# Will this change to a Trainium2 kernel pass its check?

The kernel runs 3 model parts in a row (pe, gru, lumina) on the 8 cores of one Trainium2 chip. It is written with Tile and Bass and kept as a source tree under src/, which a build step joins into one file. The check builds it, runs it in the instruction-level simulator with the race detector on, and compares the outputs with a reference. The source before the change passes.

## The change

~~~diff
--- a/src/common/vectors.py
+++ b/src/common/vectors.py
@@ -33,7 +33,7 @@
     flat = ap[:, :].flatten() if len(ap.shape) == 2 else ap[:]
     return flat.rearrange("(r p) -> r p", p=P)
 def load_early(k, batch):
-    sb, ins, engine = k.sb, k.ins, k.nc.scalar
+    sb, ins, engine = k.sb, k.ins, k.nc.gpsimd
     batch.load(engine, sb.v_ga[:, :], ins["pe_g_a"][:].rearrange("(p c) -> p c", c=8))
     batch.load(engine, sb.v_ba[:, :], ins["pe_b_a"][:].rearrange("(p c) -> p c", c=8))
     for i, name in enumerate(("pe_b_q", "pe_b_k", "pe_b_v")):
--- a/src/pe/attention.py
+++ b/src/pe/attention.py
@@ -5,7 +5,7 @@
 BANKS_MAX, BANKS_SCORE, BANKS_OUT, BANKS_EARLY = banks.of("max")[::2], banks.of("score"), banks.of("out"), banks.of("tile")
 JOBS = [(j, h) for j in range(len(CHUNKS)) for h in range(2)]
 LEAD = 1
-EARLY = 2
+EARLY = 1
 LATER = (1, 3)
 class State:
     def __init__(self, k):
@@ -89,9 +89,9 @@
     maxes = s.maxes
     units = [unit for job in JOBS for unit in units_of(job)]
     later = {}
-    for _ in range(5):
+    for call in p.beside:
         maxes.pop(0)()
-    p.rest()
+        call()
     for _ in range(LEAD):
         maxes.pop(0)()
     for i in range(len(units) + 2 + LATER[-1]):
@@ -101,7 +101,7 @@
             maxes.pop(0)()
         if 2 <= i < len(units) + 2:
             job, t, tiles = units[i - 2]
-            k.pe.after(k.dve, p.values[2] if t + tiles > 8 else None)
+            k.pe.after(k.dve, p.values[min((t + tiles - 1) // 4, 2)])
             value(k, s, job, t, tiles)
             if t + tiles == TILES:
                 later[i + LATER[0]] = lambda job=job: invert(k, s, job)
--- a/src/pe/first.py
+++ b/src/pe/first.py
@@ -1,12 +1,14 @@
-from src.common import banks, rope, tables
+from src.common import banks, rope
+from src.common.warm import warm
 from src.pe import attention, norm, project
 from src.pe.config import CHUNKS, TILES, by_block
 IDLE = {0: 10, 1: 3, 2: 3, 3: 3}
-def blank(k):
-    nc, sb = k.nc, k.sb
-    k.pool.chain(nc.gpsimd.memset(sb.pe_va[:, :, 64:192], 1.0))
-    k.pool.chain(nc.gpsimd.memset(sb.pe_qa[64:128, :, :], 0.0))
-    return k.pool.chain(nc.gpsimd.memset(sb.pe_ka[64:128, :, :], 1.0))
+def blank(k, i):
+    sb, j, h = k.sb, i // 2 % 2, i % 2
+    cols = slice(640 * j, 640 * j + 640)
+    part, value = ((sb.pe_qa[64:128, h, cols], 0.0), (sb.pe_ka[64:128, h, cols], 1.0), (sb.pe_va[:, 5 * h : 5 * h + 5, 64:192], 1.0))[i // 4]
+    k.pool.after(k.pool, k.pool.n)
+    return k.pool.chain(k.nc.gpsimd.memset(part, value))
 class First:
     def __init__(self, k, loads):
         self.k, self.loads, self.n, self.p = k, loads, norm.Norm(), project.Chunks()
@@ -15,6 +17,7 @@
         for t in tiles:
             norm.stats(self.k, self.n, t, self.loads.x[t])
             norm.rows(self.k, self.n, t)
+            self.p.blank = blank(self.k, t)
     def scale(self, t):
         norm.scale(self.k, self.n, t)
     def turn(self, t):
@@ -27,8 +30,8 @@
         self.k.pe.after(self.k.dve, self.scaled)
     def product(self, i, which):
         project.product(self.k, self.p, i, CHUNKS[i], which)
-    def value_product(self, i):
-        self.marks[i] = project.value_product(self.k, self.p, i, CHUNKS[i])
+    def value_product(self, i, *tiles):
+        self.marks[i] = project.value_product(self.k, self.p, i, CHUNKS[i], tiles)
     def values(self, i):
         project.values(self.k, self.p, i, CHUNKS[i], self.marks[i], self.bias)
     def spread(self, i):
@@ -41,8 +44,6 @@
         project.turn(self.k, self.p, i, CHUNKS[i], self.tables[i], which, line or self.k.act, bank)
 def run(k, loads):
     f = First(k, loads)
-    f.p.blank = blank(k)
-    tables.use(k, tables.GATES)
     loads.consts.done(k.pe)
     f.stats(0, 1)
     for t in range(3):
@@ -56,6 +57,7 @@
     f.fold()
     f.spread(0)
     f.turn(4)
+    warm(k, project.BANK_SPARE, 5)
     f.scale(5)
     f.stats(6)
     f.ready(0)
@@ -70,41 +72,40 @@
     f.stats(8)
     f.scale(7)
     f.turn(7)
-    f.value_product(0)
+    f.value_product(0, 0, 1, 2, 3)
     f.table(1)
     f.stats(9)
     f.spread(2)
     f.scale(8)
     f.turn(8)
+    f.scale(9)
+    f.rotate(0, 1)
     f.ready(1)
     f.product(1, 1)
-    f.scale(9)
     f.turn(9)
-    f.rotate(0, 1)
     f.rotate(0, 0, line=k.dve)
+    f.product(1, 0)
     f.values(0)
-    f.product(1, 0)
     f.table(2)
     f.rotate(1, 1)
     s = attention.begin(k, f.p, f.n)
     s.early(k, 2)
     f.ready(2)
     f.product(2, 1)
-    s.early(k, 2)
+    f.rotate(1, 0)
+    s.early(k, 1)
+    f.product(2, 0)
     f.rotate(2, 1)
-    f.product(2, 0)
-    s.early(k, 2)
-    f.value_product(1)
-    s.early(k, 2)
-    f.rotate(1, 0)
-    f.values(1)
-    f.value_product(2)
+    s.early(k, 1)
     p = f.p
-    k.norms, p.last, p.angles = f.n, f.marks[2], f.tables[2]
-    def rest():
+    k.norms, p.tables = f.n, f.tables[2]
+    def last():
         k.pe.after(k.act, k.act.n)
         f.rotate(2, 0, project.BANK_SPARE)
+        f.values(1)
+        f.value_product(2, 0, 1)
+        p.last = f.marks[2]
         f.values(2)
-    p.rest = rest
+    p.beside = (lambda: None, lambda: f.value_product(1, 0, 1), lambda: f.value_product(1, 2, 3), lambda: None, last)
     return p, s
 
--- a/src/pe/layer.py
+++ b/src/pe/layer.py
@@ -17,7 +17,8 @@
     loads = Loads(k)
     load.x_tiles(k, loads.x)
     consts.load(k, loads.consts)
-    load.projection_weights(k, loads.qkv, loads.x[0])
+    tables.use(k, tables.GATES)
+    load.projection_weights(k, loads.qkv)
     vectors.load_early(k, loads.early)
     load.angles(k, loads.angles)
     vectors.load_late(k, loads.late)
@@ -29,11 +30,11 @@
     for key, out, in_ in (*load.output_weights(k), *load.up_weights(k), *load.down_weights(k)[:4]):
         k.stream.push(key, out, in_)
     projected, s = first.run(k, loads)
-    k.pe.after(k.act, projected.angles)
+    k.pe.after(k.act, projected.tables)
     k.cols = vectors.turn(k, loads.late, project.BANK_SPARE)
     silu = mod.condition(k, (k.pool, k.cols))
     attention.run(k, projected, s)
-    k.sp.after(k.pe, projected.turns[2, 0].turned)
+    k.sp.after(k.pe, projected.last)
     k.sp.after(k.dve, projected.turns[2, 0].raw)
     load.own_rows(k, loads.own)
     for key, out, in_ in (*load.down_weights(k)[4:], *lumina_load.mod_weights(k)[:1]):
--- a/src/pe/load.py
+++ b/src/pe/load.py
@@ -13,8 +13,7 @@
     mine = x[bass.ds(k.pid, 1)]
     batch.load(nc.sync, sb.pe_xo[:, 0], mine[0:1, 0:8].squeeze(0))
     batch.load(nc.sync, sb.pe_xo[0:32, 1], mine[0:1, 8:10].squeeze(0))
-def projection_weights(k, batch, first):
-    first.done(k.act)
+def projection_weights(k, batch):
     for i, name in enumerate(("pe_w_q", "pe_w_k", "pe_w_v")):
         batch.load(k.nc.scalar, k.sb.w_qkv[:, i], k.ins[name][:, :].rearrange("(p k) n -> p k n", k=8))
 def output_weights(k):
--- a/src/pe/project.py
+++ b/src/pe/project.py
@@ -40,12 +40,12 @@
     before = s.turns.get((i - 2, which))
     k.act.after(k.dve, before.raw if before else None)
     s.raw[i, which] = k.act.mark(nc.scalar.activation(out=sb.pe_qb[:, i % 2, which, 0:n], in_=ps, func=ACT.Identity, bias=sb.v_cqk[:, which : which + 1], scale=1.0))
-def value_product(k, s, i, chunk):
+def value_product(k, s, i, chunk, tiles):
     nc, sb = k.nc, k.sb
     _, _, t0, n, _, _ = chunk
     ps = sb.bank(BANK_V)[:, 0:n]
     k.pe.after(k.dve, s.values.get(i - 1))
-    for t in range(n // P):
+    for t in tiles:
         for c in range(KC):
             at = t0 + t * P
             inst = nc.tensor.matmul(ps[:, t * P : (t + 1) * P], lhsT=sb.pe_hT[:, c, at : at + P], rhs=sb.w_qkv[:, 2, c], start=(c == 0), stop=(c == KC - 1))
~~~

## Review

The diff moves the early vector loads to the gpsimd queue, splits blank into ten memsets, and reorders value products. What do the lines of src/pe/first.py show as the order before the change?

~~~text
$ cat -n src/pe/first.py | sed -n '1,80p'
1	from src.common import banks, rope, tables
2	from src.pe import attention, norm, project
3	from src.pe.config import CHUNKS, TILES, by_block
4	IDLE = {0: 10, 1: 3, 2: 3, 3: 3}
5	def blank(k):
6	    nc, sb = k.nc, k.sb
7	    k.pool.chain(nc.gpsimd.memset(sb.pe_va[:, :, 64:192], 1.0))
8	    k.pool.chain(nc.gpsimd.memset(sb.pe_qa[64:128, :, :], 0.0))
9	    return k.pool.chain(nc.gpsimd.memset(sb.pe_ka[64:128, :, :], 1.0))
10	class First:
11	    def __init__(self, k, loads):
12	        self.k, self.loads, self.n, self.p = k, loads, norm.Norm(), project.Chunks()
13	        self.angles, self.marks, self.tables = rope.Tables(k.sb.pe_angx, project.BANK_SPARE), {}, {}
14	    def stats(self, *tiles):
15	        for t in tiles:
16	            norm.stats(self.k, self.n, t, self.loads.x[t])
17	            norm.rows(self.k, self.n, t)
18	    def scale(self, t):
19	        norm.scale(self.k, self.n, t)
20	    def turn(self, t):
21	        norm.turn(self.k, self.n, t, banks.of("tile"), project.BANK_SPARE, IDLE.get(t, 0))
22	    def fold(self):
23	        self.scaled, self.bias = project.fold(self.k, self.loads.qkv, self.loads.early)
24	    def ready(self, i):
25	        self.k.pe.after(self.k.act, self.bias)
26	        self.k.pe.after(self.k.act, self.n.copied[min(4 * i + 3, TILES - 1)])
27	        self.k.pe.after(self.k.dve, self.scaled)
28	    def product(self, i, which):
29	        project.product(self.k, self.p, i, CHUNKS[i], which)
30	    def value_product(self, i):
31	        self.marks[i] = project.value_product(self.k, self.p, i, CHUNKS[i])
32	    def values(self, i):
33	        project.values(self.k, self.p, i, CHUNKS[i], self.marks[i], self.bias)
34	    def spread(self, i):
35	        sb, c = self.k.sb, CHUNKS[i]
36	        self.loads.angles.done(self.k.pool)
37	        self.make = self.angles.spread(self.k, [(sb.pe_angn[:, a, c[0] : c[0] + c[1]], by_block(out, c)) for a, out in enumerate((sb.pe_cosT, sb.pe_sinT))])
38	    def table(self, i):
39	        self.tables[i] = self.make()
40	    def rotate(self, i, which, bank=None, line=None):
41	        project.turn(self.k, self.p, i, CHUNKS[i], self.tables[i], which, line or self.k.act, bank)
42	def run(k, loads):
43	    f = First(k, loads)
44	    f.p.blank = blank(k)
45	    tables.use(k, tables.GATES)
46	    loads.consts.done(k.pe)
47	    f.stats(0, 1)
48	    for t in range(3):
49	        f.scale(t)
50	        f.turn(t)
51	        f.stats(t + 2)
52	    f.scale(3)
53	    f.turn(3)
54	    f.stats(5)
55	    f.scale(4)
56	    f.fold()
57	    f.spread(0)
58	    f.turn(4)
59	    f.scale(5)
60	    f.stats(6)
61	    f.ready(0)
62	    f.product(0, 1)
63	    f.turn(5)
64	    f.table(0)
65	    f.product(0, 0)
66	    f.stats(7)
67	    f.spread(1)
68	    f.scale(6)
69	    f.turn(6)
70	    f.stats(8)
71	    f.scale(7)
72	    f.turn(7)
73	    f.value_product(0)
74	    f.table(1)
75	    f.stats(9)
76	    f.spread(2)
77	    f.scale(8)
78	    f.turn(8)
79	    f.ready(1)
80	    f.product(1, 1)
~~~

Lines 42 to 80 of src/pe/first.py show blank first and value_product(0) at line 73, after turn(7). The marks of rotations and value products are set in src/pe/project.py. Which waits guard the banks and the buffer pe_qb there?

~~~text
$ cat -n src/pe/project.py | sed -n '1,80p'
1	from src.common import banks, rope
2	from src.common.names import ACT, ALU, P
3	from src.pe.config import KC
4	BANK_Q, BANK_K, BANKS_TURN, BANK_V, BANK_SPARE = (banks.of(n) for n in ("q", "k", "pair", "v", "spare"))
5	def fold(k, weights, early):
6	    nc, sb = k.nc, k.sb
7	    weights.done(k.pe)
8	    early.done(k.pe)
9	    ps, pv = sb.bank(BANK_Q), sb.bank(BANK_K)[:, 0:P]
10	    for i in range(2):
11	        for c in range(KC):
12	            nc.tensor.matmul(ps[:, i : i + 1], lhsT=sb.w_qkv[:, i, c], rhs=sb.v_ba[:, c : c + 1], start=(c == 0), stop=False)
13	        inst = nc.tensor.matmul(ps[:, i : i + 1], lhsT=sb.v_bqkv[:, i], rhs=sb.k_ones[0:1, 0:1], start=False, stop=True)
14	    qk = k.pe.mark(inst)
15	    for c in range(KC):
16	        nc.tensor.matmul(pv, lhsT=sb.v_ba[:, c : c + 1].broadcast_to([P, P]), rhs=sb.w_qkv[:, 2, c], start=(c == 0), stop=False)
17	    v = k.pe.mark(nc.tensor.matmul(pv, lhsT=sb.k_ones[0:1, :], rhs=sb.v_bqkv[:, 2], start=False, stop=True))
18	    early.done(k.dve)
19	    gains = k.dve.mark(nc.vector.tensor_copy(sb.v_gaf[:, :], sb.v_ga[:, :]))
20	    k.dve.after(k.pe, qk)
21	    nc.vector.tensor_copy(sb.v_cqk[:, :], ps[:, 0:2])
22	    k.act.after(k.pe, v)
23	    bias = k.act.mark(nc.scalar.copy(sb.pe_cvb[:, :], pv))
24	    k.dve.after(k.pe, v)
25	    k.dve.after(k.dve, gains)
26	    for c in range(KC):
27	        inst = nc.vector.tensor_scalar_mul(sb.w_qkv[:, :, c], sb.w_qkv[:, :, c], sb.v_gaf[:, c : c + 1])
28	    return k.dve.mark(inst), bias
29	class Chunks:
30	    def __init__(self):
31	        self.raw, self.turns, self.values = {}, {}, {}
32	def product(k, s, i, chunk, which):
33	    nc, sb = k.nc, k.sb
34	    _, _, t0, n, _, _ = chunk
35	    ps = sb.bank((BANK_Q, BANK_K)[which])[:, 0:n]
36	    k.pe.after(k.act, s.raw.get((i - 1, which)))
37	    for c in range(KC):
38	        inst = nc.tensor.matmul(ps, lhsT=sb.w_qkv[:, which, c], rhs=sb.pe_hT[:, c, t0 : t0 + n], start=(c == 0), stop=(c == KC - 1))
39	    k.act.after(k.pe, k.pe.mark(inst))
40	    before = s.turns.get((i - 2, which))
41	    k.act.after(k.dve, before.raw if before else None)
42	    s.raw[i, which] = k.act.mark(nc.scalar.activation(out=sb.pe_qb[:, i % 2, which, 0:n], in_=ps, func=ACT.Identity, bias=sb.v_cqk[:, which : which + 1], scale=1.0))
43	def value_product(k, s, i, chunk):
44	    nc, sb = k.nc, k.sb
45	    _, _, t0, n, _, _ = chunk
46	    ps = sb.bank(BANK_V)[:, 0:n]
47	    k.pe.after(k.dve, s.values.get(i - 1))
48	    for t in range(n // P):
49	        for c in range(KC):
50	            at = t0 + t * P
51	            inst = nc.tensor.matmul(ps[:, t * P : (t + 1) * P], lhsT=sb.pe_hT[:, c, at : at + P], rhs=sb.w_qkv[:, 2, c], start=(c == 0), stop=(c == KC - 1))
52	    return k.pe.mark(inst)
53	def turn(k, s, i, chunk, tables, which, line, bank=None):
54	    sb = k.sb
55	    _, _, t0, n, _, _ = chunk
56	    cols, dst = slice(t0, t0 + n), (sb.pe_qa, sb.pe_ka)[which]
57	    k.dve.after(k.act, tables)
58	    before, t1, t2 = s.turns.get((i - 1, which)), sb.pe_t1[:, which, 0:n], sb.pe_t2[:, which, 0:n]
59	    mark = rope.products(k, sb.pe_qb[:, i % 2, which, 0:n], (k.act, s.raw[i, which]), sb.pe_cosT[:, cols], sb.pe_sinT[:, cols], t1, t2, before.turned if before else None)
60	    if before:
61	        before.hold(k.pe)
62	    outs = [(slice(0, 64), dst[0:64, 0, cols], line), (slice(64, 128), dst[0:64, 1, cols], line)]
63	    s.turns[i, which] = rope.add(k, mark, BANKS_TURN[which] if bank is None else bank, n, t1, t2, outs)
64	def values(k, s, i, chunk, mark, bias):
65	    nc, sb = k.nc, k.sb
66	    _, _, t0, n, _, _ = chunk
67	    ps = sb.bank(BANK_V)[:, 0:n].rearrange("p (t f) -> p t f", f=P)
68	    a, tiles = t0 // P, n // P
69	    k.dve.after(k.pe, mark)
70	    k.dve.after(k.act, bias)
71	    for h, at in ((0, 0), (1, 192)):
72	        add = sb.pe_cvb[:, 64 * h : 64 * h + 64].unsqueeze(1).broadcast_to([P, tiles, 64])
73	        inst = nc.vector.tensor_tensor(out=sb.pe_va[:, a : a + tiles, at : at + 64], in0=ps[:, :, 64 * h : 64 * h + 64], in1=add, op=ALU.add)
74	    s.values[i] = k.dve.mark(inst)
~~~

The diff quotes the rest of run in src/pe/first.py. The file src/pe/attention.py holds early, begin and run. Which scores, maxes and values does it issue, and which waits stand before them?

~~~text
$ cat -n src/pe/attention.py | sed -n '1,80p'
1	from src.common import banks, softmax, tables
2	from src.common.names import AXIS, P
3	from src.pe.config import CHUNKS, SCALE, TILES
4	PIECES = ((0, 512), (512, 768))
5	BANKS_MAX, BANKS_SCORE, BANKS_OUT, BANKS_EARLY = banks.of("max")[::2], banks.of("score"), banks.of("out"), banks.of("tile")
6	JOBS = [(j, h) for j in range(len(CHUNKS)) for h in range(2)]
7	LEAD = 1
8	EARLY = 2
9	LATER = (1, 3)
10	class State:
11	    def __init__(self, k):
12	        self.max_ring, self.score_ring = softmax.Pass(BANKS_MAX), softmax.Pass(BANKS_SCORE)
13	        self.early_ring = softmax.Pass(BANKS_EARLY)
14	        self.rows, self.scored, self.weighed, self.inverse, self.divided = {}, {}, {}, {}, {}
15	        self.first, self.maxes = [], []
16	        for i, job in enumerate(JOBS):
17	            first, second, finish = max_units(k, self, job, self.early_ring if i < EARLY else self.max_ring)
18	            (self.first if i < EARLY else self.maxes).extend(first)
19	            self.maxes += [*second, finish]
20	    def early(self, k, count):
21	        for _ in range(count):
22	            self.first.pop(0)()
23	def max_units(k, s, job, ring):
24	    sb, nc = k.sb, k.nc
25	    j, h = job
26	    _, _, t0, n, _, _ = CHUNKS[j]
27	    tiles = n // P
28	    def unit(t, i):
29	        k0, width = PIECES[i]
30	        softmax.max_unit(k, (ring, s.max_ring)[i], sb.pe_qa[:, h, t0 + t * P : t0 + (t + 1) * P], sb.pe_ka[:, h], k0, width, sb.pe_m2[:, h, t, i : i + 1])
31	    def finish():
32	        m = sb.pe_m1[:, h, 0:tiles]
33	        k.dve.after(*s.max_ring.read[s.max_ring.count - 1])
34	        mark = k.dve.mark(nc.vector.reduce_max(out=m, in_=sb.pe_m2[:, h, 0:tiles], axis=AXIS.X))
35	        s.rows[job] = softmax.max_rows(k, m, mark, tiles, s.max_ring, sb.pe_qa[64:65, h, t0 : t0 + n], k.dve)
36	    return [lambda t=t: unit(t, 0) for t in range(tiles)], [lambda t=t: unit(t, 1) for t in range(tiles)], finish
37	def units_of(job):
38	    tiles = 512 // CHUNKS[job[0]][3]
39	    return [(job, t, tiles) for t in range(0, TILES, tiles)]
40	def score(k, s, job, t, tiles):
41	    sb, (j, h) = k.sb, job
42	    _, _, t0, n, _, _ = CHUNKS[j]
43	    probs = (sb.pe_PT0, sb.pe_PT1)[h]
44	    if t == 0:
45	        k.pe.after(k.dve, s.rows[job])
46	    free = (k.pe, s.weighed.get((j - 1, h, t + tiles - 1)))
47	    keys = [sb.pe_ka[:, h, u * P : (u + 1) * P] for u in range(t, t + tiles)]
48	    s.scored[job, t] = softmax.score_unit(k, s.score_ring, sb.pe_qa[:, h, t0 : t0 + n], keys, n, SCALE, probs[:, t : t + tiles, 0:n], free)
49	def value(k, s, job, t, tiles):
50	    sb, (j, h) = k.sb, job
51	    n = CHUNKS[j][3]
52	    probs = (sb.pe_PT0, sb.pe_PT1)[h]
53	    if t == 0:
54	        k.pe.after(k.dve, s.divided.get((j - 1, h)))
55	    for u in range(t, t + tiles):
56	        s.weighed[j, h, u] = softmax.value_unit(k, sb.bank(BANKS_OUT[h])[:, 0:n], sb.pe_va[:, u, h * P : h * P + P], probs[:, u, 0:n], s.scored[job, t], u == 0, u == TILES - 1)
57	def invert(k, s, job):
58	    sb, (j, h) = k.sb, job
59	    n = CHUNKS[j][3]
60	    mine, sums = softmax.halves(h == 1)
61	    k.act.after(k.pe, s.weighed[j, h, TILES - 1])
62	    k.act.after(k.dve, s.divided.get((j - 1, h)))
63	    k.act.chain(softmax.log(k, sb.pe_ln[mine, 0:n], sb.bank(BANKS_OUT[h])[sums, 0:n]))
64	    s.inverse[job] = k.act.mark(softmax.inverse(k, sb.pe_rl[mine, 0:n], sb.pe_ln[mine, 0:n]))
65	def divide(k, s, job):
66	    sb, (j, h) = k.sb, job
67	    _, _, _, n, each, own = CHUNKS[j]
68	    mine = softmax.halves(h == 1)[0]
69	    src = sb.bank(BANKS_OUT[h])[mine, 0:n].rearrange("p (c w) -> p c w", w=each)
70	    rec = sb.pe_rl[mine, 0:n].rearrange("p (c w) -> p c w", w=each)
71	    k.dve.after(k.act, s.inverse[job])
72	    s.divided[job] = k.dve.mark(k.nc.vector.tensor_mul(sb.pe_mix[mine, :, own : own + each], src, rec))
73	    if h == 1:
74	        k.pool.after(k.dve, s.divided[job])
75	        k.x.scatter(f"mix{j}", sb.pe_mixall[:, :, own : own + each], sb.pe_mix[:, :, own : own + each])
76	def begin(k, p, n):
77	    for which in range(2):
78	        p.turns[0, which].hold(k.pe)
79	    k.pe.after(k.pool, p.blank)
80	    k.pe.after(k.act, n.copied[TILES - 1])
~~~

Lines 32 to 74 of src/pe/project.py show one bank BANK_V for all chunks, guarded by s.values of chunk i-1, and pe_qb guarded by turns i-2; lines 76 to 80 of src/pe/attention.py start begin. What do the rest of begin and run wait on?

~~~text
$ cat -n src/pe/attention.py | sed -n '76,130p'
76	def begin(k, p, n):
77	    for which in range(2):
78	        p.turns[0, which].hold(k.pe)
79	    k.pe.after(k.pool, p.blank)
80	    k.pe.after(k.act, n.copied[TILES - 1])
81	    return State(k)
82	def run(k, p, s):
83	    for i in (1, 2):
84	        p.turns[i, 1].hold(k.pe)
85	    for which in range(2):
86	        k.pe.after(k.act, p.raw[2, which])
87	    k.pe.after(*s.early_ring.read[s.early_ring.count - 1])
88	    tables.use(k, tables.ATTENTION)
89	    maxes = s.maxes
90	    units = [unit for job in JOBS for unit in units_of(job)]
91	    later = {}
92	    for _ in range(5):
93	        maxes.pop(0)()
94	    p.rest()
95	    for _ in range(LEAD):
96	        maxes.pop(0)()
97	    for i in range(len(units) + 2 + LATER[-1]):
98	        if i < len(units):
99	            score(k, s, *units[i])
100	        if maxes:
101	            maxes.pop(0)()
102	        if 2 <= i < len(units) + 2:
103	            job, t, tiles = units[i - 2]
104	            k.pe.after(k.dve, p.values[2] if t + tiles > 8 else None)
105	            value(k, s, job, t, tiles)
106	            if t + tiles == TILES:
107	                later[i + LATER[0]] = lambda job=job: invert(k, s, job)
108	                later[i + LATER[1]] = lambda job=job: divide(k, s, job)
109	        if i in later:
110	            later[i]()
111	    return s
~~~

Lines 12 to 19 of src/pe/attention.py build the early units with softmax.Pass over BANKS_EARLY. The imports name src/common/softmax.py. How does Pass guard a bank, and what do max_unit, max_rows and score_unit wait on?

~~~text
$ cat -n src/common/softmax.py | sed -n '1,80p'
1	from src.common.names import ACT, AXIS, P
2	class Pass:
3	    def __init__(self, banks):
4	        self.banks, self.count, self.written, self.read = banks, 0, {}, {}
5	    def take(self, k):
6	        u = self.count
7	        self.count += 1
8	        if u >= len(self.banks):
9	            k.pe.after(*self.read[u - len(self.banks)])
10	        return u, self.banks[u % len(self.banks)]
11	def max_unit(k, ring, q, keys, k0, n, out):
12	    nc = k.nc
13	    u, bank = ring.take(k)
14	    ps = k.sb.bank(bank, -(-n // 512))
15	    for at in range(0, n, 512):
16	        m = min(512, n - at)
17	        inst = nc.tensor.matmul(ps[:, at : at + m], lhsT=q, rhs=keys[:, k0 + at : k0 + at + m], start=True, stop=True)
18	    ring.written[u] = k.pe.mark(inst)
19	    k.dve.after(k.pe, ring.written[u])
20	    ring.read[u] = (k.dve, k.dve.mark(nc.vector.reduce_max(out=out, in_=ps[:, 0:n], axis=AXIS.X)))
21	def max_rows(k, m, mark, count, ring, q_row, copier):
22	    nc = k.nc
23	    u, bank = ring.take(k)
24	    ps = k.sb.bank(bank)[64:65, 0 : count * P]
25	    k.pe.after(k.dve, mark)
26	    for i in range(count):
27	        inst = nc.tensor.matmul(ps[:, i * P : (i + 1) * P], lhsT=m[:, i : i + 1], rhs=k.sb.k_minus[:, :], start=True, stop=True)
28	    ring.written[u] = k.pe.mark(inst)
29	    copier.after(k.pe, ring.written[u])
30	    copy = nc.scalar.copy if copier is k.act else nc.vector.tensor_copy
31	    ring.read[u] = (copier, copier.mark(copy(q_row, ps)))
32	    return ring.read[u][1]
33	def score_unit(k, ring, q, keys, n, scale, probs, probs_free):
34	    nc = k.nc
35	    u, bank = ring.take(k)
36	    ps = k.sb.bank(bank)[:, 0 : len(keys) * n].rearrange("p (t n) -> p t n", n=n)
37	    for t, tile in enumerate(keys):
38	        inst = nc.tensor.matmul(ps[:, t], lhsT=tile, rhs=q, start=True, stop=True)
39	    ring.written[u] = k.pe.mark(inst)
40	    k.act.after(k.pe, ring.written[u])
41	    k.act.after(*probs_free)
42	    ring.read[u] = (k.act, k.act.mark(nc.scalar.activation(out=probs, in_=ps, func=ACT.Exp, scale=scale)))
43	    return ring.read[u][1]
44	def value_unit(k, out, values, probs, probs_mark, first, last):
45	    k.pe.after(k.act, probs_mark)
46	    return k.pe.mark(k.nc.tensor.matmul(out, lhsT=values, rhs=probs, start=first, stop=last))
47	def halves(odd):
48	    return (slice(64, 128), slice(0, 64)) if odd else (slice(0, 64), slice(64, 128))
49	def log(k, out, sums):
50	    return k.nc.scalar.activation(out=out, in_=sums, func=ACT.Ln)
51	def inverse(k, out, logs):
52	    return k.nc.scalar.activation(out=out, in_=logs, func=ACT.Exp, scale=-1.0)
~~~

The bank names q, k, pair, v, spare, max, score, out and tile come from banks.of in src/pe/project.py line 4 and src/pe/attention.py line 5. Which bank numbers does src/common/banks.py define?

~~~text
$ grep -rnE . src/common/banks.py
1:from src.common.stages import STAGES
2:ROWS = (
3:    ("tile", (0, 1), "start", "qkv", ()),
4:    ("q", (2,), "start", "qkv", ()),
5:    ("k", (3,), "start", "qkv", ()),
6:    ("pair", (4, 5), "start", "qkv", ()),
7:    ("v", (6,), "start", "qkv", ()),
8:    ("spare", (7,), "start", "qkv", ()),
9:    ("max", (0, 1, 2, 3), "qkv", "att", ("tile", "q", "k")),
10:    ("score", (4, 5), "att", "att", ()),
11:    ("out", (6, 7), "att", "att", ()),
12:    ("own", (2, 3), "wo", "wo", ()),
13:    ("wo", (0, 1, 2, 3), "wo", "wo", ("own",)),
14:    ("norm", (4, 5), "wo", "wo", ()),
15:    ("mod", (7,), "wo", "up", ()),
16:    ("warm_wo", (6,), "wo", "wo", ()),
17:    ("up", (0, 1, 2, 3, 6, 7, 4, 5), "up", "up", ("mod",)),
18:    ("down", (0, 1, 2, 3), "down", "down", ()),
19:    ("rows0", (4, 7), "gru_out", "gru_out", ()),
20:    ("gate_rx", (0, 1), "gru", "gru", ()),
21:    ("gate_z", (2, 3), "gru", "gru", ()),
22:    ("gate_h", (4,), "gru", "gru", ()),
23:    ("state", (5, 6), "down", "gru", ()),
24:    ("warm_gru", (7,), "gru", "gru", ()),
25:    ("shift", (7, 3), "gru", "gru", ("gate_z", "warm_gru")),
26:    ("angles", (1,), "gru", "gru", ("gate_rx",)),
27:    ("late", (1, 3), "gru", "gru_out", ("gate_rx", "gate_z", "shift", "angles")),
28:    ("norm_x", (0, 2), "gru_out", "l_in", ()),
29:    ("rows1_late", (5,), "gru_out", "l_in", ()),
30:    ("warm_in", (3,), "l_in", "l_in", ()),
31:    ("pack", (0, 1, 2), "l_qkv", "l_qkv", ()),
32:    ("mean", (3, 4, 5), "l_qkv", "l_qkv", ()),
33:    ("l_v", (6, 7), "l_qkv", "l_qkv", ()),
34:    ("l_score", (0, 1, 2), "l_att", "l_att", ()),
35:    ("l_max", (3, 4, 5), "l_att", "l_att", ()),
36:    ("l_out", (3, 4, 5), "l_att", "l_att", ("l_max",)),
37:    ("l_row", (6, 7), "l_att", "l_att", ()),
38:    ("warm_att", (7,), "l_att", "l_att", ("l_row",)),
39:    ("early", (7,), "l_att", "l_att", ("l_row", "warm_att")),
40:    ("part", (0, 1, 2, 6), "l_wo", "l_wo", ()),
(62 lines in all)
~~~

Line 104 of src/pe/attention.py and lines 5 to 10 of src/common/softmax.py show the value waits and ring waits; src/common/banks.py puts v in bank 6 and out in banks 6 and 7. What does src/pe/layer.py load around first.run, and who uses the marks angles and turned?

~~~text
$ cat -n src/pe/layer.py | sed -n '1,70p'
1	from src.common import banks, consts, tables, vectors
2	from src.common.lines import Batch
3	from src.common.warm import warm
4	from src.gru import layer as gru_layer
5	from src.lumina import layer as lumina_layer
6	from src.lumina import load as lumina_load
7	from src.lumina import mod
8	from src.pe import attention, first, load, mlp, output, project
9	from src.pe.config import TILES
10	class Loads:
11	    def __init__(self, k):
12	        tc = k.tc
13	        self.early, self.late, self.consts, self.qkv = (Batch(tc, n) for n in ("early", "late", "consts", "qkv"))
14	        self.angles, self.own = Batch(tc, "angles"), Batch(tc, "own")
15	        self.x = [Batch(tc, f"x{t}") for t in range(TILES)]
16	def start(k):
17	    loads = Loads(k)
18	    load.x_tiles(k, loads.x)
19	    consts.load(k, loads.consts)
20	    load.projection_weights(k, loads.qkv, loads.x[0])
21	    vectors.load_early(k, loads.early)
22	    load.angles(k, loads.angles)
23	    vectors.load_late(k, loads.late)
24	    return loads
25	def run(k):
26	    nc, sb = k.nc, k.sb
27	    loads = start(k)
28	    loads.x[TILES - 1].done(k.sp)
29	    for key, out, in_ in (*load.output_weights(k), *load.up_weights(k), *load.down_weights(k)[:4]):
30	        k.stream.push(key, out, in_)
31	    projected, s = first.run(k, loads)
32	    k.pe.after(k.act, projected.angles)
33	    k.cols = vectors.turn(k, loads.late, project.BANK_SPARE)
34	    silu = mod.condition(k, (k.pool, k.cols))
35	    attention.run(k, projected, s)
36	    k.sp.after(k.pe, projected.turns[2, 0].turned)
37	    k.sp.after(k.dve, projected.turns[2, 0].raw)
38	    load.own_rows(k, loads.own)
39	    for key, out, in_ in (*load.down_weights(k)[4:], *lumina_load.mod_weights(k)[:1]):
40	        k.stream.push(key, out, in_)
41	    warm(k, attention.BANKS_SCORE[1], 12)
42	    mod_loads = lumina_load.mod_weights(k)
43	    k.x.arrived(k.sp, "mix2")
44	    for (key, out, in_), free in zip(mod_loads[1:3], ((k.pe, s.weighed[2, 1, 9]), (k.dve, s.divided[2, 1]))):
45	        k.stream.push(key, out, in_, [free])
46	    x_mark = output.own_transposed(k, loads.own, (s.max_ring.read[s.max_ring.count - 1],) * 2)
47	    k.stream.push(*mod_loads[3], [(k.dve, x_mark)])
48	    def idle(i):
49	        if i == 0:
50	            k.pe.after(k.dve, s.divided[2, 1])
51	            mod.columns(k, silu, (6, 7))
52	            warm(k, banks.of("warm_wo"), 4)
53	        else:
54	            k.mod = mod.columns(k, silu, (0, 1, 2, 3, 4, 5, 8))
55	            warm(k, banks.of("warm_wo"), 4)
56	    h2 = output.run(k, x_mark, s, idle)
57	    tables.use(k, tables.GELU)
58	    act, x2_mark = mlp.up(k, h2, (mod.BANK, mod.send(k, k.mod, h2)))
59	    tables.use(k, tables.GATES)
60	    for line in (k.act, k.dve):
61	        k.x.departed(line, k.x.sent)
62	    gru_layer.prefetch(k, lumina_load.projection_weights(k))
63	    lumina_layer.prefetch_early(k)
64	    k.gains = mod.gains(k)
65	    entry = gru_layer.Entry(k, gru_layer.small_loads(k, [(k.pe, k.wo_done)]))
66	    angles = lumina_layer.Angles(k)
67	    return mlp.down(k, act, x2_mark, entry.chunk), entry, angles
~~~

Line 2 of src/pe/layer.py imports Batch from src/common/lines.py. What do after, mark, chain, load and done do there, and does a Batch count depend on the engine that loads?

~~~text
$ grep -rnE . src/common/lines.py
1:class Line:
2:    def __init__(self, tc, engine, name):
3:        self.e, self.name = engine, name
4:        self.sem = tc.alloc_semaphore(f"line_{name}")
5:        self.n = 0
6:        self.seen = {}
7:    def mark(self, inst):
8:        inst.then_inc(self.sem, 1)
9:        self.n += 1
10:        return self.n
11:    def chain(self, inst):
12:        value = self.mark(inst)
13:        self.after(self, value)
14:        return value
15:    def after(self, line, value):
16:        if value and self.seen.get(line.name, 0) < value:
17:            self.e.wait_ge(line.sem, value)
18:            self.seen[line.name] = value
19:class Batch:
20:    def __init__(self, tc, name):
21:        self.name, self.sem, self.n = name, tc.alloc_semaphore(f"batch_{name}"), 0
22:    def load(self, engine, out, in_):
23:        engine.dma_start(out=out, in_=in_).then_inc(self.sem, 16)
24:        self.n += 16
25:        return self
26:    def done(self, line):
27:        if line.seen.get(self.name, 0) < self.n:
28:            line.e.wait_ge(self.sem, self.n)
29:            line.seen[self.name] = self.n
~~~

src/common/lines.py line 23 increments a batch by 16 on any engine and line 11 chains a mark with a wait. The memory that the changed reads and writes touch is allotted by names such as pe_qa, pe_hT, w_qkv and pe_cvb. In which rows of src are these names placed and with what stages?

~~~text
$ grep -rnE 'pe_qa|pe_ka|pe_va|pe_hT|w_qkv|pe_cvb|pe_xo|pe_t1|pe_t2|pe_cosT|pe_sinT|pe_qb|v_ga|v_ba|v_bqkv|pe_m2|pe_PT' src
src/pe/first.py:7:    k.pool.chain(nc.gpsimd.memset(sb.pe_va[:, :, 64:192], 1.0))
src/pe/first.py:8:    k.pool.chain(nc.gpsimd.memset(sb.pe_qa[64:128, :, :], 0.0))
src/pe/first.py:9:    return k.pool.chain(nc.gpsimd.memset(sb.pe_ka[64:128, :, :], 1.0))
src/pe/first.py:37:        self.make = self.angles.spread(self.k, [(sb.pe_angn[:, a, c[0] : c[0] + c[1]], by_block(out, c)) for a, out in enumerate((sb.pe_cosT, sb.pe_sinT))])
src/pe/norm.py:40:    dst = sb.pe_hT[:, :, at : at + n].rearrange("p k (c i b) -> p k i c b", c=8, i=blocks)[:, :, t - first]
src/pe/output.py:13:            nc.tensor.transpose(ps[:, i, 0:P], sb.pe_xo[:, 0, c * P : (c + 1) * P], sb.k_ident[:, :])
src/pe/output.py:14:            inst = nc.tensor.transpose(ps[:, i, P:OWN], sb.pe_xo[0:32, 1, c * P : (c + 1) * P], sb.k_ident[0:32, 0:32])
src/pe/project.py:12:            nc.tensor.matmul(ps[:, i : i + 1], lhsT=sb.w_qkv[:, i, c], rhs=sb.v_ba[:, c : c + 1], start=(c == 0), stop=False)
src/pe/project.py:13:        inst = nc.tensor.matmul(ps[:, i : i + 1], lhsT=sb.v_bqkv[:, i], rhs=sb.k_ones[0:1, 0:1], start=False, stop=True)
src/pe/project.py:16:        nc.tensor.matmul(pv, lhsT=sb.v_ba[:, c : c + 1].broadcast_to([P, P]), rhs=sb.w_qkv[:, 2, c], start=(c == 0), stop=False)
src/pe/project.py:17:    v = k.pe.mark(nc.tensor.matmul(pv, lhsT=sb.k_ones[0:1, :], rhs=sb.v_bqkv[:, 2], start=False, stop=True))
src/pe/project.py:19:    gains = k.dve.mark(nc.vector.tensor_copy(sb.v_gaf[:, :], sb.v_ga[:, :]))
src/pe/project.py:23:    bias = k.act.mark(nc.scalar.copy(sb.pe_cvb[:, :], pv))
src/pe/project.py:27:        inst = nc.vector.tensor_scalar_mul(sb.w_qkv[:, :, c], sb.w_qkv[:, :, c], sb.v_gaf[:, c : c + 1])
src/pe/project.py:38:        inst = nc.tensor.matmul(ps, lhsT=sb.w_qkv[:, which, c], rhs=sb.pe_hT[:, c, t0 : t0 + n], start=(c == 0), stop=(c == KC - 1))
src/pe/project.py:42:    s.raw[i, which] = k.act.mark(nc.scalar.activation(out=sb.pe_qb[:, i % 2, which, 0:n], in_=ps, func=ACT.Identity, bias=sb.v_cqk[:, which : which + 1], scale=1.0))
src/pe/project.py:51:            inst = nc.tensor.matmul(ps[:, t * P : (t + 1) * P], lhsT=sb.pe_hT[:, c, at : at + P], rhs=sb.w_qkv[:, 2, c], start=(c == 0), stop=(c == KC - 1))
src/pe/project.py:56:    cols, dst = slice(t0, t0 + n), (sb.pe_qa, sb.pe_ka)[which]
src/pe/project.py:58:    before, t1, t2 = s.turns.get((i - 1, which)), sb.pe_t1[:, which, 0:n], sb.pe_t2[:, which, 0:n]
src/pe/project.py:59:    mark = rope.products(k, sb.pe_qb[:, i % 2, which, 0:n], (k.act, s.raw[i, which]), sb.pe_cosT[:, cols], sb.pe_sinT[:, cols], t1, t2, before.turned if before else None)
src/pe/project.py:72:        add = sb.pe_cvb[:, 64 * h : 64 * h + 64].unsqueeze(1).broadcast_to([P, tiles, 64])
src/pe/project.py:73:        inst = nc.vector.tensor_tensor(out=sb.pe_va[:, a : a + tiles, at : at + 64], in0=ps[:, :, 64 * h : 64 * h + 64], in1=add, op=ALU.add)
src/pe/plan.py:6:    ("w_qkv", W_QKV, (P, 3, 8, P), BF, "start", "qkv"),
src/pe/plan.py:12:    ("pe_hT", A0, (P, 8, 1280), BF, "start", "qkv"),
src/pe/plan.py:14:    ("pe_qb", A0 + 20736, (P, 2, 2, 512), BF, "start", "qkv"),
src/pe/plan.py:15:    ("pe_t1", A0 + 26624, (P, 2, 512), BF, "start", "qkv"),
src/pe/plan.py:16:    ("pe_t2", W_DN + 40960, (P, 2, 512), BF, "start", "qkv"),
src/pe/plan.py:17:    ("pe_cvb", A0 + 28672, (P, P), F32, "start", "qkv"),
src/pe/plan.py:18:    ("pe_qa", A0 + 29184, (P, 2, 1280), BF, "start", "att"),
src/pe/plan.py:19:    ("pe_ka", A0 + 34304, (P, 2, 1280), BF, "start", "att"),
src/pe/plan.py:20:    ("pe_va", A0 + 39424, (P, 10, 256), BF, "start", "att"),
src/pe/plan.py:21:    ("pe_cosT", A0 + 44544, (P, 1280), BF, "start", "qkv"),
src/pe/plan.py:22:    ("pe_sinT", A0 + 47104, (P, 1280), BF, "start", "qkv"),
src/pe/plan.py:24:    ("v_bqkv", A0 + 53504, (1, 3, P), BF, "start", "qkv"),
src/pe/plan.py:27:    ("pe_PT0", A0, (P, 10, 512), BF, "att", "att"),
src/pe/plan.py:28:    ("pe_PT1", A0 + 10240, (P, 10, 512), BF, "att", "att"),
src/pe/plan.py:29:    ("pe_m2", A0 + 20480, (P, 2, 4, 2), F32, "att", "att"),
src/pe/plan.py:34:    ("pe_xo", A0 + 44544, (P, 2, 1024), BF, "att", "att"),
src/pe/attention.py:30:        softmax.max_unit(k, (ring, s.max_ring)[i], sb.pe_qa[:, h, t0 + t * P : t0 + (t + 1) * P], sb.pe_ka[:, h], k0, width, sb.pe_m2[:, h, t, i : i + 1])
src/pe/attention.py:34:        mark = k.dve.mark(nc.vector.reduce_max(out=m, in_=sb.pe_m2[:, h, 0:tiles], axis=AXIS.X))
(62 lines in all)
~~~

src/pe/plan.py lines 12, 27 and 28 put pe_PT0 and pe_PT1 over pe_hT, so the reads of late value products have to come before the score writes over the same bytes. Line 39 of src/pe/layer.py pushes the first of the mod weights after sp's waits. Which bases do the plans place over w_qkv?

~~~text
$ grep -rnE '\("(l_th|l_c0|l_silu|l_w_mod|l_mod|r_|g_|l_w)[a-z0-9_]*", |^W_|^[A-Z_0-9, ]+ = .*[0-9]{3}|W_QKV' src
src/pe/config.py:2:TOKENS, WIDTH, HIDDEN = 1280, 1024, 4096
src/pe/config.py:7:SCALE = 0.125
src/pe/config.py:8:CHUNKS = ((0, 4, 0, 512, 64, 0), (4, 4, 512, 512, 64, 64), (8, 2, 1024, 256, 32, 128))
src/pe/plan.py:2:W_QKV, W_O, W_UP, W_DN, A0 = 4096, 10240, 26624, 92160, 157696
src/pe/plan.py:3:X_TILES = W_DN + 45056
src/pe/plan.py:6:    ("w_qkv", W_QKV, (P, 3, 8, P), BF, "start", "qkv"),
src/pe/attention.py:4:PIECES = ((0, 512), (512, 768))
src/gru/config.py:1:STEPS, SEQ, UNITS = 6, 16, 768
src/gru/config.py:2:GROUPS, EACH = 4, 192
src/gru/config.py:5:UNIT_ROWS = tuple((j, 0, 192 * j, 128) for j in range(4)) + tuple((4 + j // 2, 64 * (j % 2), 192 * j + 128, 64) for j in range(4))
src/gru/plan.py:3:W0 = 4096
src/gru/plan.py:4:G0 = A0 + 29184 + 10240
src/gru/plan.py:6:    ("g_w_in", W0, (P, 6, 2304), BF, "down", "gru"),
src/gru/plan.py:7:    ("g_w_back", W0 + 27648, (P, 6, 2304), BF, "down", "gru"),
src/gru/plan.py:8:    ("g_w_o", W0 + 55296, (P, 6, 768), BF, "down", "l_wo"),
src/gru/plan.py:9:    ("g_h", G0, (P, 192), F32, "down", "gru"),
src/gru/plan.py:10:    ("g_hs", G0 + 768, (P, 192), F32, "gru", "gru"),
src/gru/plan.py:11:    ("g_hb", G0 + 1536, (P, 192), BF, "down", "gru"),
src/gru/plan.py:13:    ("g_zh", G0 + 4608, (P, 192), F32, "gru", "gru"),
src/gru/plan.py:14:    ("g_nu", G0 + 5376, (P, 192), F32, "gru", "gru"),
src/gru/plan.py:15:    ("g_zhb", G0 + 6144, (P, 192), BF, "gru", "gru"),
src/gru/plan.py:16:    ("g_nub", G0 + 6528, (P, 192), BF, "gru", "gru"),
src/gru/plan.py:17:    ("g_b_in", G0 + 6912, (1, 2304), BF, "down", "gru"),
src/gru/plan.py:18:    ("g_b_o", G0 + 11520, (1, 768), BF, "down", "l_wo"),
src/gru/plan.py:19:    ("g_r", A0 + 25856, (P, 192), F32, "gru", "gru"),
src/gru/plan.py:20:    ("g_z", A0 + 26624, (P, 192), F32, "gru", "gru"),
src/gru/plan.py:21:    ("g_n", A0 + 27392, (P, 192), F32, "gru", "gru"),
src/gru/plan.py:22:    ("g_t", A0 + 28160, (P, 192), F32, "gru", "gru"),
src/gru/plan.py:23:    ("g_y1", W_DN + 16384, (P, 2, 768), BF, "gru", "l_wo"),
src/gru/load.py:8:    return by_unit("g_w_back", k.sb.g_w_back, k.ins["gru_w_back"])
src/gru/load.py:10:    return by_unit("g_w_o", k.sb.g_w_o, k.ins["gru_w_o"])
src/common/arena.py:3:FIRST, END = 16512, 229344
src/common/arena.py:4:BANK = 512
src/common/names.py:7:P = 128
src/lumina/config.py:2:TOKENS, WIDTH, HIDDEN = 256, 1536, 4096
src/lumina/config.py:9:SCALE = 0.125
src/lumina/config.py:10:GRU_WIDTH = 768
src/lumina/plan.py:3:W0 = 68608
src/lumina/plan.py:4:V0 = 4096
src/lumina/plan.py:5:L0, L1 = A0, A0 + 29184 + 18048
(56 lines in all)
~~~

src/lumina/plan.py has V0 at 4096. Which lumina tiles lie over w_qkv?

~~~text
$ cat -n src/lumina/plan.py | sed -n '1,62p'
1	from src.common.names import BF, F32, P
2	from src.pe.plan import A0, W_DN
3	W0 = 68608
4	V0 = 4096
5	L0, L1 = A0, A0 + 29184 + 18048
6	ROWS = (
7	    ("l_w_qkv", W0, (P, 12, 576), BF, "down", "l_qkv"),
8	    ("l_w_o", W0 + 13824, (P, 2, 1536), BF, "down", "l_wo"),
9	    ("l_w_mod0", A0 + 29184, (P, 12, 640), BF, "wo", "wo"),
10	    ("l_w_mod3", A0 + 44544, (P, 12, 128), BF, "wo", "wo"),
11	    ("l_w_mod1", 4096, (P, 12, 256), BF, "att", "wo"),
12	    ("l_w_mod2", A0 + 20736, (P, 12, 128), BF, "wo", "wo"),
13	    ("l_w_gate", W0 + 47616, (P, 12, 512), BF, "gru", "l_ff"),
14	    ("l_w_up", W0 + 59904, (P, 12, 512), BF, "gru", "l_ff"),
15	    ("l_w_down", W0 + 72192, (P, 4, 1536), BF, "gru", "l_down"),
16	    ("l_silu", 3264, (P, 12), BF, "start", "wo"),
17	    ("l_modown", 3296, (P, 9), F32, "start", "gru"),
18	    ("l_mod", 3360, (P, 8, 9), F32, "start", "end"),
19	    ("l_g1", 3648, (P, 12), F32, "start", "end"),
20	    ("l_g2", 3712, (P, 12), F32, "start", "end"),
21	    ("l_th", 3776, (P, 12), F32, "start", "gru"),
22	    ("l_c0", 3872, (P, 12), F32, "start", "gru"),
23	    ("l_nT", L0 + 1536, (P, 6, 32), BF, "l_in", "l_in"),
24	    ("l_cx", L0 + 1920, (P, 6, 32), F32, "l_in", "l_in"),
25	    ("l_sqx", L0 + 2688, (P, 6, 32), BF, "l_in", "l_in"),
26	    ("l_rx", L0 + 3072, (P, 2, 32), F32, "l_in", "l_in"),
27	    ("l_nall", L0 + 7680, (P, 8, 6, 32), BF, "up", "l_qkv"),
28	    ("l_sh", 3936, (P, 12), BF, "start", "end"),
29	    ("l_brow", W0 + 22272, (P, 576), BF, "gru", "l_qkv"),
30	    ("l_f0", L0 + 5120, (P, 576), F32, "gru", "l_in"),
31	    ("l_f1", L0 + 10752, (P, 576), F32, "gru", "l_in"),
32	    ("l_f2", L0 + 13056, (P, 576), F32, "gru", "l_in"),
33	    ("l_f3", L0 + 15360, (P, 576), F32, "gru", "l_in"),
34	    ("l_f4", L0 + 52480, (P, 576), F32, "gru", "l_in"),
35	    ("l_f5", W0 + 19968, (P, 576), F32, "gru", "l_in"),
36	    ("l_xT", L1, (P, 6, 32), BF, "l_in", "l_wo"),
37	    ("l_angx", W0 + 84480, (P, 8, 2, 32, 2), BF, "gru", "l_in"),
38	    ("l_angn", L0 + 7424, (P, 2, 2, 32), BF, "up", "l_in"),
39	    ("l_cosT", W0 + 86784, (P, 256), BF, "gru", "l_qkv"),
40	    ("l_sinT", W0 + 87296, (P, 256), BF, "gru", "l_qkv"),
41	    ("l_recv", V0, (P, 8, 384), BF, "l_in", "l_down"),
42	    ("l_h2all", V0 + 6144, (P, 8, 12, 32), BF, "l_in", "l_ff"),
43	    ("l_sq", V0 + 18432, (P, 3, 256), BF, "l_qkv", "l_qkv"),
44	    ("l_rs", V0 + 19968, (P, 3, 256), F32, "l_qkv", "l_qkv"),
45	    ("l_ln", V0 + 23040, (P, 3, 256), F32, "l_qkv", "l_qkv"),
46	    ("l_qg", V0 + 26112, (P, 3, 256), BF, "l_qkv", "l_qkv"),
47	    ("l_t1", V0 + 27648, (P, 3, 256), BF, "l_qkv", "l_qkv"),
48	    ("l_t2", V0 + 29184, (P, 3, 256), BF, "l_qkv", "l_qkv"),
49	    ("l_qa", W_DN + 19456, (P, 3, 256), BF, "gru", "l_att"),
50	    ("l_ka", W_DN + 20992, (P, 3, 256), BF, "gru", "l_att"),
51	    ("l_va", W_DN + 22528, (P, 2, 3, 128), BF, "gru", "l_att"),
52	    ("l_PT", V0 + 35328, (P, 3, 2, 256), BF, "l_att", "l_att"),
53	    ("l_lnr", V0 + 38400, (P, 2, 256), F32, "l_att", "l_att"),
54	    ("l_rl", V0 + 40448, (P, 2, 256), F32, "l_att", "l_att"),
55	    ("l_m2", V0 + 42496, (P, 6), BF, "l_att", "l_att"),
56	    ("l_mix", V0 + 42528, (P, 2, 256), BF, "l_in", "l_wo"),
57	    ("l_send", V0 + 43552, (P, 8, 12, 32), BF, "l_wo", "l_down"),
58	    ("l_x2", V0 + 18432, (P, 12, 32), F32, "l_wo", "l_down"),
59	    ("l_x2b", V0 + 19968, (P, 12, 32), BF, "l_wo", "l_wo"),
60	    ("l_c", V0 + 20736, (P, 12, 32), F32, "l_wo", "l_wo"),
61	    ("l_sq2", V0 + 22272, (P, 12, 32), BF, "l_wo", "l_wo"),
62	    ("l_rstd", V0 + 23040, (P, 2, 32), F32, "l_wo", "l_wo"),
~~~

src/lumina/plan.py line 11 lays l_w_mod1 at 4096, exactly over w_qkv, with stage att. In what order does mod_weights in src/lumina/load.py list l_w_mod1, and which push therefore relies on projected.last?

~~~text
$ cat -n src/lumina/load.py | sed -n '1,30p'
1	def rows(k, name):
2	    return k.ins[name][:, :].rearrange("(k p) n -> p k n", p=128)
3	def projection_weights(k):
4	    ins, sb = k.ins, k.sb
5	    q, key, v = rows(k, "lumina_w_q"), rows(k, "lumina_w_k"), rows(k, "lumina_w_v")
6	    parts = ((0, q[:, :, 0:128]), (128, key[:, :, 0:128]), (256, q[:, :, 128:192]), (320, key[:, :, 128:192]), (384, v))
7	    return [(f"l_qkv{i}", sb.l_w_qkv[:, :, at : at + src.shape[2]], src) for i, (at, src) in enumerate(parts)]
8	def output_weights(k):
9	    w, sb = k.ins["lumina_w_o"], k.sb
10	    return [("l_w_o0", sb.l_w_o[:, 0], w[0:128, :]), ("l_w_o1", sb.l_w_o[0:64, 1], w[128:192, :])]
11	def mod_weights(k):
12	    sb, src = k.sb, rows(k, "lumina_w_mod")
13	    parts = ((sb.l_w_mod1, 768, 256), (sb.l_w_mod0, 0, 640), (sb.l_w_mod2, 640, 128), (sb.l_w_mod3, 1024, 128))
14	    return [(f"l_mod{i}", dst[:, :, :], src[:, :, at : at + n]) for i, (dst, at, n) in enumerate(parts)]
15	def mlp_weights(k):
16	    sb, out = k.sb, []
17	    for key, dst, name in (("l_gate", sb.l_w_gate, "lumina_w_gate"), ("l_up", sb.l_w_up, "lumina_w_up")):
18	        src = rows(k, name)
19	        out.append((key, [(dst[:, c], src[:, c]) for c in range(src.shape[1])]))
20	    src = rows(k, "lumina_w_down")
21	    out.append(("l_down", [(sb.l_w_down[:, c, at : at + 512], src[:, c, at : at + 512]) for c in range(src.shape[1]) for at in range(0, 1536, 512)]))
22	    return out
23	def angles(k, batch):
24	    for i, name in enumerate(("lumina_cos", "lumina_sin")):
25	        batch.load(k.nc.gpsimd, k.sb.l_angn[:, i], k.ins[name][:, :].rearrange("(t p) d -> p t d", p=128))
~~~

mod_weights lists l_w_mod1 first, so the push after projected.last is the one that lands on w_qkv. No hazard named so far stays open on the lines read. Does the check of the changed kernel agree with a pass?

## Verdict

1. The change splits blank into ten pool memsets, moves the early loads to gpsimd, issues value products 1 and 2 beside the first maxes, and sets EARLY to 1.
2. Blank: the ten slices cover the same parts of pe_qa, pe_ka and pe_va as the three memsets before; each is chained, and begin (attention.py line 79) waits for the last one.
3. Early batch: one engine loads it, and PE and DVE wait for its whole count.
4. pe_hT under pe_PT0 and pe_PT1, w_qkv under l_w_mod1: PE runs the last value product before any score, and ACT waits for scores. The l_w_mod1 push follows sp's wait for the new p.last, a later PE mark than turned.
5. Bank 6 weighs most: of the values marks, value waits at t=0 for values[0] alone. After the last DVE read, ring units 5 to 8 are issued before the first value; unit 7 waits for read 5, which DVE runs after values(2). So bank 6 is free, and values[1] and values[2] guard pe_va at tiles 4 and 8.
6. Bank 7: PE waits for tables[2] before vectors.turn, and for the latest ACT mark before rotate(2, 0).
7. Row maxes: by units 10, 20, 30, 40 and 45, 11, 21, 31, 37 and 37 are popped beyond the first five (37 are all there are); 9, 18, 27, 32 and 37 are needed.
8. Waits name earlier marks, so no cycle arises.

Forecast: passes.

## The check

~~~text
tile_stack_pe_gru_lumina.py: 47 modules, 2042 lines
Relative error of output 0 in the simulator: 2.944e-03
Relative error of output 1 in the simulator: 4.073e-03
Relative error of output 2 in the simulator: 4.554e-03
1 passed
~~~

## What the pass rests on

The check passed with three outputs below 5e-3, so the reading of a pass was right. The l_w_mod1 push onto w_qkv rests on the wait for projected.last. Where does lib/concourse name the race detector?

~~~text
$ grep -rnE 'RaceCondition|race_detect|vector.?clock|happens.?before' lib/concourse
(library or docs, not printed)
~~~

src/pe/layer.py now holds the changed wait before own_rows and the down weights. Which lines stand between the wait for last and the push of l_w_mod1?

~~~text
$ cat -n src/pe/layer.py | sed -n '28,48p'
28	    loads = start(k)
29	    loads.x[TILES - 1].done(k.sp)
30	    for key, out, in_ in (*load.output_weights(k), *load.up_weights(k), *load.down_weights(k)[:4]):
31	        k.stream.push(key, out, in_)
32	    projected, s = first.run(k, loads)
33	    k.pe.after(k.act, projected.tables)
34	    k.cols = vectors.turn(k, loads.late, project.BANK_SPARE)
35	    silu = mod.condition(k, (k.pool, k.cols))
36	    attention.run(k, projected, s)
37	    k.sp.after(k.pe, projected.last)
38	    k.sp.after(k.dve, projected.turns[2, 0].raw)
39	    load.own_rows(k, loads.own)
40	    for key, out, in_ in (*load.down_weights(k)[4:], *lumina_load.mod_weights(k)[:1]):
41	        k.stream.push(key, out, in_)
42	    warm(k, attention.BANKS_SCORE[1], 12)
43	    mod_loads = lumina_load.mod_weights(k)
44	    k.x.arrived(k.sp, "mix2")
45	    for (key, out, in_), free in zip(mod_loads[1:3], ((k.pe, s.weighed[2, 1, 9]), (k.dve, s.divided[2, 1]))):
46	        k.stream.push(key, out, in_, [free])
47	    x_mark = output.own_transposed(k, loads.own, (s.max_ring.read[s.max_ring.count - 1],) * 2)
48	    k.stream.push(*mod_loads[3], [(k.dve, x_mark)])
~~~

The grep pointed to lib/concourse/race_detector.pyi lines 41 to 54 and 141, and did not say how races are judged; src/pe/layer.py line 37 stands ahead of the l_w_mod1 push at line 41. Does that stub say whether order or time decides?

~~~text
$ cat -n lib/concourse/race_detector.pyi | sed -n '60,139p'
(library or docs, not printed)
~~~

The stub's lines 73 to 75 name a clock of an engine that goes along with a remote DMA; likely, then, order decides a race and not overlap in time. The wait in src/pe/layer.py line 37 is set back to the old mark. Does the check then report the l_w_mod1 load against the value product?

The wait of sp for projected.last at src/pe/layer.py line 37 holds back the push of l_w_mod1, which lies at byte 4096 exactly over w_qkv. In the change, value_product(2) runs on PE after rotate(2, 0), so the old mark turns[2, 0].turned no longer covers its reads of w_qkv[:, 2]. With that mark, DVE's raw mark at line 38 comes earlier still, and the stream waits only for older loads on its lane. The load then has no order behind the last product, and the race detector should name it.

~~~diff
--- a/src/pe/layer.py
+++ b/src/pe/layer.py
@@ -34,7 +34,7 @@
     k.cols = vectors.turn(k, loads.late, project.BANK_SPARE)
     silu = mod.condition(k, (k.pool, k.cols))
     attention.run(k, projected, s)
-    k.sp.after(k.pe, projected.last)
+    k.sp.after(k.pe, projected.turns[2, 0].turned)
     k.sp.after(k.dve, projected.turns[2, 0].raw)
     load.own_rows(k, loads.own)
     for key, out, in_ in (*load.down_weights(k)[4:], *lumina_load.mod_weights(k)[:1]):
~~~

Likely a data race: RaceCondition between the DMA on the sp queue that writes l_w_mod1 and PE's reads of w_qkv in a value product of chunk 1 or 2.

~~~text
tile_stack_pe_gru_lumina.py: 47 modules, 2042 lines
E   concourse.bass_interp.WorkerRaceCondition: Worker process crashed during simulation: 1 (exit code 1), 2 (exit code 1), 3 (exit code 1), 4 (exit code 1), 5 (exit code 1), 6 (exit code 1), 7 (exit code 1), 8 (exit code 1)
E   Worker 1 raised bass_rust.RaceCondition: Single-core race (core 0)
E   WRITE(timed_kernel/l_w_mod1_179) without proper synchronization with prior op READ(timed_kernel/w_qkv_117) which is PE instruction #301, but this WRITE is only synchronized with PE instructions through #292. The current op is SDMA packets on HWDGE queue of SP (qSPDynamicHW) engines 0,1,2,3,4,5,6,7,8,9,10,11,12,13,14,15 (#47 on engine 0).
E   Prior Instruction I-950 :  PE Matmult out=[dt.float32@psum_banks_set+3200:[[4096, 128], [1, 128]]] in=[dt.bfloat16@timed_kernel/w_qkv_117_set+2048:[[3072, 128], [1, 128]], dt.bfloat16@timed_kernel/pe_hT_123_set+1152:[[10240, 128], [1, 128]]] start_tensor_calc=True stop_tensor_calc=False tile_size=(128, 128) tile_position=(0, 0)  layer=timed_kernel
E   Current Instruction I-1471 :  SP DMACopy wait:S[stream_0]>=48 out=[dt.bfloat16@timed_kernel/l_w_mod1_179_set:[[3072, 128], [256, 12], [1, 256]]] in=[dt.bfloat16@lumina_w_mod_set+768:[[1152, 128], [147456, 12], [1, 256]]] queue=qSPDynamicHW mode=Copy oob_is_err=True cce_op=AluOpType.bypass single_packet=False ant_dge_precooked=True  update:S[stream_0]+=16 layer=timed_kernel
E   Prior READ AP: PhysicalAccessPattern(ap=[[3072, 128], [1, 128]], offset=2048, dtype=dt.bfloat16, dynamic_ap_info=None, memref='timed_kernel/w_qkv_117', memsetref='timed_kernel/w_qkv_117_set', shape_register=None, bass_ap=None)
E   Current WRITE AP: PhysicalAccessPattern(ap=[[3072, 128], [256, 12], [1, 256]], offset=0, dtype=dt.bfloat16, dynamic_ap_info=None, memref='timed_kernel/l_w_mod1_179', memsetref='timed_kernel/l_w_mod1_179_set', shape_register=None, bass_ap=None)
E   Shadow view of prior READ:167
E   Shadow view of current WRITE:631
E   Prior Instruction Traceback:
E     File "test_sim_stack_pe_gru_lumina.py", line 1161, in test_tile_stack_pe_gru_lumina
E       _rtest()
E     File "test_sim_stack_pe_gru_lumina.py", line 867, in test_tile_stack_pe_gru_lumina
E       _ret = tile_stack_pe_gru_lumina_kernel(tc, ins, outs)
E     File "src/main.py:36, in tile_stack_pe_gru_lumina_kernel
E       schedule__run(k)
E     File "src/schedule.py:15, in schedule__run
E       schedule__stages(k)
E     File "src/schedule.py:20, in schedule__stages
E       y, entry, angles = pe_layer__run(k)
E     File "src/pe/layer.py:36, in pe_layer__run
E       pe_attention__run(k, projected, s)
E     File "src/pe/attention.py:94, in pe_attention__run
E       call()
E     File "src/pe/first.py:106, in last
E       f.value_product(2, 0, 1)
E     File "src/pe/first.py:34, in value_product
E       self.marks[i] = pe_project__value_product(self.k, self.p, i, pe_config__CHUNKS[i], tiles)
E     File "src/pe/project.py:51, in pe_project__value_product
E       inst = nc.tensor.matmul(ps[:, t * common_names__P : (t + 1) * common_names__P], lhsT=sb.pe_hT[:, c, at : at + common_names__P], rhs=sb.w_qkv[:, 2, c], start=(c == 0), stop=(c == pe_config__KC - 1))
E   Current Instruction Traceback:
E     File "test_sim_stack_pe_gru_lumina.py", line 1161, in test_tile_stack_pe_gru_lumina
E       _rtest()
E     File "test_sim_stack_pe_gru_lumina.py", line 867, in test_tile_stack_pe_gru_lumina
E       _ret = tile_stack_pe_gru_lumina_kernel(tc, ins, outs)
E     File "src/main.py:36, in tile_stack_pe_gru_lumina_kernel
E       schedule__run(k)
E     File "src/schedule.py:15, in schedule__run
E       schedule__stages(k)
E     File "src/schedule.py:20, in schedule__stages
...
E     File "src/common/stream.py:14, in push
E       self.sp.e.dma_start(out=out, in_=in_).then_inc(self.sems[lane], 16)
E   caused by RuntimeError: in instruction I-1471: OpDebugInfo(OpDebugInfoData { op_name: None, tensorizer_id: None, filename: Some("tile_stack_pe_gru_lumina.py"), lineno: Some(119), bass_funcname: Some("common_stream__Stream.push"), kernel_name: Some("test_tile_stack_pe_gru_lumina:timed_kernel"), 
E   (The other workers' errors are in this exception's `raised`, and on stderr.)
1 failed
~~~

## Why

In src/lumina/plan.py, l_w_mod1 has offset 4096, the offset of w_qkv in src/pe/plan.py, and covers the same bytes. The change issues value_product(2, 0, 1) after rotate(2, 0), so its PE reads of w_qkv come later than the mark turns[2, 0].turned. In src/pe/layer.py, sp now waits for projected.last, the mark of that product, before l_w_mod1 is pushed. With this wait set back to the old mark, the run failed with a RaceCondition: the l_w_mod1 write was synchronized with PE only through #292, while the w_qkv read was #301. The runs do not isolate the other orders, such as those on bank 6 and the split memsets. In these versions, the l_w_mod1 push held where sp's awaited PE mark stood at or after PE's last w_qkv read, and failed where it stood before.

Read before the verdict: src/pe/first.py:1-80, src/pe/project.py:1-80, src/pe/attention.py:1-80, src/pe/attention.py:76-130, src/common/softmax.py:1-80, src/pe/layer.py:1-70, src/lumina/plan.py:1-62, src/lumina/load.py:1-30.
